# Will this change to a Trainium2 kernel pass its check?

The kernel runs 3 model parts in a row (sdxl, openelm, qwen317) on the 8 cores of one Trainium2 chip. It is written with Tile and Bass and kept as a source tree under src/, which a build step joins into one file. The check builds it, runs it in the instruction-level simulator with the race detector on, and compares the outputs with a reference. The source before the change passes.

## The change

~~~diff
--- a/src/common/pipeline.py
+++ b/src/common/pipeline.py
@@ -107,22 +107,24 @@
     done = {(k.sems.pe, len(banks.ps)): reads, (k.sems.act, n_mt): [*acts, *banks.ps]}
     with k.tc.tile_critical(name="gates", done=done):
         rounds(k, Evacuations(k, banks), 0, hid, tokens, turns, *rest)
-def ups(k, group, reads, first, turns, parts, together):
+def ups(k, group, reads, first, turns, parts):
     hid, tokens, _, *rest = first
     n_mt, acts = len(rest[2]), rest[4]
     chains, act, dve, done = -(-n_mt * tokens // 512), 0, n_mt, {}
-    for tile, args in parts:
+    for tile, _, _, args in parts:
         outs = len(args[0])
         chains, act, dve = chains + outs, act + (outs + 1) // 2, dve + outs // 2
         done[k.sems.act, act], done[k.sems.dve, dve] = [tile], [tile]
-    banks = Banks(k, group, 512)
-    done[k.sems.act, act] += banks.ps
-    done[k.sems.dve, dve] += [hid, *acts, *banks.ps]
+    banks = {name: Banks(k, name, 512) for name in dict.fromkeys([group, *(own for _, own, _, _ in parts)])}
+    all_banks = [ps for own in banks.values() for ps in own.ps]
+    done[k.sems.act, act] += all_banks
+    done[k.sems.dve, dve] += [hid, *acts, *all_banks]
     done[k.sems.pe, chains] = reads
     with k.tc.tile_critical(name="ups", done=done):
-        ev = Evacuations(k, banks)
+        ev = Evacuations(k, banks[group])
         ready = rounds(k, ev, 1, hid, tokens, turns, *rest)
-        for _, args in parts:
+        for _, own, together, args in parts:
+            ev.banks = banks[own]
             down(k, ev, ready, *args, together)
             ready = None
 def products(k, group, reads, part, outs, lhs, rhs, mts, cols, together=1):
--- a/src/qwen317/ffn.py
+++ b/src/qwen317/ffn.py
@@ -6,24 +6,25 @@
     j, m = (n % 4, n // 4) if n < 12 else (4, n - 12) if n < 15 else (5, 0)
     return k.tile(f"q_w{('gate', 'up')[which]}{j}")[:, m, cols]
 TURNS = [[0, 4, 8], [1, 5, 9], [2, 6, 10], [3, 7, 11], [12, 13, 14, 15]]
-def run(k, between):
+def run(k, before, between):
     hT, hid = k.tile("q_hT_all"), k.tile("q_hid")
     rhs = lambda n: hT[:, :, 16 * n : 16 * n + 16]
     acts = [k.tile(f"q_act{n}") for n in range(6)]
     tiles = lambda name: [k.tile(f"q_w{name}{j}") for j in range(6)]
     first = (hid, P, cfg.KT, rhs, lambda i, n, cols: weight(k, i, n, cols), cfg.MTS, ACT.Silu, acts)
+    before()
     pipeline.gates(k, "mm", [k.whole("q_hT_all"), *tiles("gate")], first, TURNS)
+    between()
     parts, downs = [], [[k.tile(f"q_wdown{n}{mt}") for mt in range(6)] for n in range(2)]
     for n, (lo, hi, cols) in enumerate(cfg.PARTS):
         part, count = k.tile(f"q_part{n}"), (hi - lo) // cols
         down = lambda c, mt, n=n, cols=cols: downs[n][mt][:, cols * c : cols * (c + 1)]
-        parts.append((part, ([part[:, c, :] for c in range(count)], lambda mt: hid[:, mt, :], down, len(cfg.MTS), cols), count))
-    pipeline.ups(k, "mm", [k.whole("q_hT_all"), hid, *tiles("up"), *downs[0]], first, TURNS, [parts[0][:2]], parts[0][2])
+        outs = [part[:, c, :] for c in range(count)]
+        parts.append((part, ("mm", "last")[n], (count, 1)[n], (outs, lambda mt: hid[:, mt, :], down, len(cfg.MTS), cols)))
+    pipeline.ups(k, "mm", [k.whole("q_hT_all"), hid, *tiles("up"), *downs[0], *downs[1]], first, TURNS, parts)
     k.nc.gpsimd.tensor_copy(k.tile("q_loaded")[0:1, :], hT[0:1, 0, 0:1])
-    send_part(k, 0)
-    between()
-    pipeline.products(k, "mm", [hid, *downs[1]], parts[1][0], *parts[1][1], parts[1][2])
-    send_part(k, 1)
+    for n in range(2):
+        send_part(k, n)
 def rows_of(n):
     return slice(*(at // 16 for at in cfg.PARTS[n][:2]))
 def send_part(k, n):
--- a/src/schedule.py
+++ b/src/schedule.py
@@ -137,14 +137,10 @@
     warm(k, 4)
 def qwen(k):
     at(k, "q_ffn")
-    k.arena.set_banks(tr=(0, 1), mm=(2, 3, 6, 7), bg=(4, 5), wide=(0, 1), warm=(4,))
+    k.arena.set_banks(tr=(0, 1), mm=(2, 3, 6, 7), bg=(4,), last=(5, 4), wide=(0, 1), warm=(4,))
     ffn.store(k, 0)
-    q_ffn.run(k, lambda: k.exchange.to_first("o_y_all0", k.tile("o_y0")[:]))
+    q_ffn.run(k, lambda: k.exchange.to_first("o_y_all0", k.tile("o_y0")[:]), lambda: second_half(k))
     y2 = q_ffn.begin(k)
-    y1 = o_ffn.begin(k, 1, "bg")
-    o_ffn.total(k, 1, y1)
-    k.nc.vector.tensor_copy(k.tile("o_y1")[:], y1)
-    k.exchange.to_first("o_y_all1", k.tile("o_y1")[:])
     o_ffn.store(k, 0, "s")
     o_ffn.store(k, 1, "a")
     at(k, "q_out")
@@ -153,6 +149,11 @@
     q_ffn.finish(k, 1, y2[1])
     q_ffn.store(k, "      sa")
     q_ffn.store(k, "    pp  ")
+def second_half(k):
+    y1 = o_ffn.begin(k, 1, "bg")
+    o_ffn.total(k, 1, y1)
+    k.nc.vector.tensor_copy(k.tile("o_y1")[:], y1)
+    k.exchange.to_first("o_y_all1", k.tile("o_y1")[:])
 def run_all(tc, ins, outs):
     k = Core(tc, ins, outs)
     with tc.sbuf_pool(name="arena", bufs=1) as sbuf, tc.psum_pool(name="banks", bufs=1) as psum, tc.manual_schedule():
~~~

## Review

No result is printed yet beyond the change itself, which calls before, then gates, then between, then ups. What do the unchanged begin, finish, send_part and store of src/qwen317/ffn.py do?

~~~text
$ cat -n src/qwen317/ffn.py | sed -n '1,80p'
1	from src.common import pipeline
2	from src.common.core import ACT, P
3	from src.qwen317 import config as cfg
4	from src.qwen317.inputs import residual
5	def weight(k, which, n, cols):
6	    j, m = (n % 4, n // 4) if n < 12 else (4, n - 12) if n < 15 else (5, 0)
7	    return k.tile(f"q_w{('gate', 'up')[which]}{j}")[:, m, cols]
8	TURNS = [[0, 4, 8], [1, 5, 9], [2, 6, 10], [3, 7, 11], [12, 13, 14, 15]]
9	def run(k, between):
10	    hT, hid = k.tile("q_hT_all"), k.tile("q_hid")
11	    rhs = lambda n: hT[:, :, 16 * n : 16 * n + 16]
12	    acts = [k.tile(f"q_act{n}") for n in range(6)]
13	    tiles = lambda name: [k.tile(f"q_w{name}{j}") for j in range(6)]
14	    first = (hid, P, cfg.KT, rhs, lambda i, n, cols: weight(k, i, n, cols), cfg.MTS, ACT.Silu, acts)
15	    pipeline.gates(k, "mm", [k.whole("q_hT_all"), *tiles("gate")], first, TURNS)
16	    parts, downs = [], [[k.tile(f"q_wdown{n}{mt}") for mt in range(6)] for n in range(2)]
17	    for n, (lo, hi, cols) in enumerate(cfg.PARTS):
18	        part, count = k.tile(f"q_part{n}"), (hi - lo) // cols
19	        down = lambda c, mt, n=n, cols=cols: downs[n][mt][:, cols * c : cols * (c + 1)]
20	        parts.append((part, ([part[:, c, :] for c in range(count)], lambda mt: hid[:, mt, :], down, len(cfg.MTS), cols), count))
21	    pipeline.ups(k, "mm", [k.whole("q_hT_all"), hid, *tiles("up"), *downs[0]], first, TURNS, [parts[0][:2]], parts[0][2])
22	    k.nc.gpsimd.tensor_copy(k.tile("q_loaded")[0:1, :], hT[0:1, 0, 0:1])
23	    send_part(k, 0)
24	    between()
25	    pipeline.products(k, "mm", [hid, *downs[1]], parts[1][0], *parts[1][1], parts[1][2])
26	    send_part(k, 1)
27	def rows_of(n):
28	    return slice(*(at // 16 for at in cfg.PARTS[n][:2]))
29	def send_part(k, n):
30	    src, dst = k.tile(f"q_part{n}")[:].rearrange("p c n -> p (c n)"), k.tile("q_part_all")[:, slice(*cfg.PARTS[n][:2])]
31	    k.exchange.scatter(("q_part_all", "q_part_all:1")[n], src, "R (S q) c -> S (R q) c", dst=dst)
32	def begin(k):
33	    banks = [k.bank("wide", [P, cfg.PIECE])[rows_of(n)] for n in range(2)]
34	    for n, ps in enumerate(banks):
35	        residual(k, ps, rows_of(n))
36	    return banks
37	def finish(k, n, ps):
38	    rows, got, y = rows_of(n), k.tile("q_part_all"), k.tile("q_y_all")
39	    for j in range(rows.start // 16, rows.stop // 16):
40	        out = ps[j // 2 * 32 - rows.start : j // 2 * 32 - rows.start + 32, :]
41	        k.nc.tensor.matmul(out, k.tile("sum32")[:, j % 2, :], got[:, j * cfg.PIECE : (j + 1) * cfg.PIECE], start=False, stop=j % 2 == 1)
42	    k.nc.vector.tensor_copy(y[rows, 0, :], ps)
43	    k.exchange.to_first(("q_y_all", "q_y_all:1")[n], rows=rows)
44	def store(k, engines):
45	    every, rows = k.tile("q_y_all"), k.outs[2].rearrange("(s q) n -> q s n", s=8)
46	    for j, engine in enumerate(engines):
47	        if engine != " ":
48	            k.store(rows[:, :, j * cfg.PIECE : (j + 1) * cfg.PIECE], every[16 * j : 16 * j + 16, :, :], engine)
~~~

The change moves the second openelm half into the middle of q_ffn.run. What order of stages and which bank groups does src/schedule.py give around the function qwen?

~~~text
$ cat -n src/schedule.py | sed -n '95,172p'
95	    warm(k, 2)
96	    ffn.reduce(k, 1, y1)
97	    ffn.send_out(k, 1)
98	def openelm(k):
99	    at(k, "o_in")
100	    k.nc.gpsimd.memset(k.tile("o_V")[:, :, :, 64:65], 1.0)
101	    o_inputs.run(k)
102	    at(k, "o_qkv")
103	    o_qkv.run(k)
104	    at(k, "o_kv")
105	    o_qkv.share_kv(k)
106	    resume(k, "o_attn", early=True)
107	    o_attn.attend(k)
108	    at(k, "o_wo")
109	    o_attn.project(k)
110	    o_ffn.sums(k)
111	    k.filler.drain()
112	    warm(k, 3)
113	    k.nc.gpsimd.tensor_copy(k.tile("mark")[0:1], k.tile("o_h2T_all0")[0:1, 0, 0:1])
114	    o_attn.share(k, 1)
115	    for half in range(2):
116	        ffn.send_part(k, 0, half)
117	    resume(k, "o_ffn0", behind=k.nc.gpsimd.memset(k.tile("mark")[:], 0.0))
118	    ffn.store(k, 1)
119	    k.exchange.settle(1)
120	    o_ffn.critical(k, 0, "mm")
121	    k.exchange.settle()
122	    k.stream.gate(k.exchange.gates(early=True))
123	    ffn.reduce(k, 0)
124	    ffn.send_out(k, 0)
125	    k.filler.add(o_ffn.background(k, 1, "bg"))
126	    k.filler.take(5)
127	    y1 = o_ffn.begin(k, 0, "wide")
128	    at(k, "o_red0")
129	    o_ffn.total(k, 0, y1)
130	    at(k, "q_in")
131	    k.nc.gpsimd.memset(k.tile("o_y_all0")[:, 0, 0:1], 0.0)
132	    q_inputs.run(k, y1)
133	    k.exchange.settle()
134	    k.stream.gate(k.exchange.gates(early=True))
135	    k.filler.drain()
136	    o_ffn.send_parts(k, 1)
137	    warm(k, 4)
138	def qwen(k):
139	    at(k, "q_ffn")
140	    k.arena.set_banks(tr=(0, 1), mm=(2, 3, 6, 7), bg=(4, 5), wide=(0, 1), warm=(4,))
141	    ffn.store(k, 0)
142	    q_ffn.run(k, lambda: k.exchange.to_first("o_y_all0", k.tile("o_y0")[:]))
143	    y2 = q_ffn.begin(k)
144	    y1 = o_ffn.begin(k, 1, "bg")
145	    o_ffn.total(k, 1, y1)
146	    k.nc.vector.tensor_copy(k.tile("o_y1")[:], y1)
147	    k.exchange.to_first("o_y_all1", k.tile("o_y1")[:])
148	    o_ffn.store(k, 0, "s")
149	    o_ffn.store(k, 1, "a")
150	    at(k, "q_out")
151	    q_ffn.finish(k, 0, y2[0])
152	    q_ffn.store(k, "sasa    ")
153	    q_ffn.finish(k, 1, y2[1])
154	    q_ffn.store(k, "      sa")
155	    q_ffn.store(k, "    pp  ")
156	def run_all(tc, ins, outs):
157	    k = Core(tc, ins, outs)
158	    with tc.sbuf_pool(name="arena", bufs=1) as sbuf, tc.psum_pool(name="banks", bufs=1) as psum, tc.manual_schedule():
159	        k.arena = Arena(sbuf, psum, REGIONS + o_plan.REGIONS + q_plan.REGIONS, USES + o_plan.USES + q_plan.USES)
160	        loads = {**load.weights(k), **o_load.weights(k), **q_load.weights(k)}
161	        k.stream = Stream(k, [(name, loads[name]) for name in LOADS])
162	        k.exchange, k.filler, k.sems = Exchange(k), Filler(), Sems(k)
163	        sdxl(k)
164	        openelm(k)
165	        qwen(k)
166	        k.exchange.close()
~~~

The listings show that run computes the second part with products on mm and then sends it. Hazards: a done key overwritten, exchange order. Where are q_wdown, q_part, PARTS, MTS and PIECE set?

~~~text
$ grep -rnE 'q_wdown|q_part|PARTS|MTS|PIECE|q_loaded|q_wup|q_wgate' src
src/qwen317/config.py:5:MTS = range(0, HID, 128)
src/qwen317/config.py:6:PIECE = WIDTH // 8
src/qwen317/config.py:7:PARTS = [(0, 1536, 512), (1536, 2048, 256)]
src/qwen317/plan.py:2:from src.qwen317.config import PARTS
src/qwen317/plan.py:10:    *[region(f"q_wdown{n}{m}", [hi - lo], BF16, ("q_in", "q_ffn")[n], "q_ffn", "q_ffn") for n, (lo, hi, _) in enumerate(PARTS) for m in range(6)],
src/qwen317/plan.py:18:    region("q_loaded", [1], BF16, "q_ffn", "q_ffn"),
src/qwen317/plan.py:19:    *[region(f"q_part{n}", [(hi - lo) // cols, cols], BF16, "q_ffn", "end") for n, (lo, hi, cols) in enumerate(PARTS)],
src/qwen317/plan.py:23:    use("q_part_all", "x_a", [2048], "q_in", "q_out"),
src/qwen317/ffn.py:14:    first = (hid, P, cfg.KT, rhs, lambda i, n, cols: weight(k, i, n, cols), cfg.MTS, ACT.Silu, acts)
src/qwen317/ffn.py:16:    parts, downs = [], [[k.tile(f"q_wdown{n}{mt}") for mt in range(6)] for n in range(2)]
src/qwen317/ffn.py:17:    for n, (lo, hi, cols) in enumerate(cfg.PARTS):
src/qwen317/ffn.py:18:        part, count = k.tile(f"q_part{n}"), (hi - lo) // cols
src/qwen317/ffn.py:20:        parts.append((part, ([part[:, c, :] for c in range(count)], lambda mt: hid[:, mt, :], down, len(cfg.MTS), cols), count))
src/qwen317/ffn.py:22:    k.nc.gpsimd.tensor_copy(k.tile("q_loaded")[0:1, :], hT[0:1, 0, 0:1])
src/qwen317/ffn.py:28:    return slice(*(at // 16 for at in cfg.PARTS[n][:2]))
src/qwen317/ffn.py:30:    src, dst = k.tile(f"q_part{n}")[:].rearrange("p c n -> p (c n)"), k.tile("q_part_all")[:, slice(*cfg.PARTS[n][:2])]
src/qwen317/ffn.py:31:    k.exchange.scatter(("q_part_all", "q_part_all:1")[n], src, "R (S q) c -> S (R q) c", dst=dst)
src/qwen317/ffn.py:33:    banks = [k.bank("wide", [P, cfg.PIECE])[rows_of(n)] for n in range(2)]
src/qwen317/ffn.py:38:    rows, got, y = rows_of(n), k.tile("q_part_all"), k.tile("q_y_all")
src/qwen317/ffn.py:41:        k.nc.tensor.matmul(out, k.tile("sum32")[:, j % 2, :], got[:, j * cfg.PIECE : (j + 1) * cfg.PIECE], start=False, stop=j % 2 == 1)
src/qwen317/ffn.py:48:            k.store(rows[:, :, j * cfg.PIECE : (j + 1) * cfg.PIECE], every[16 * j : 16 * j + 16, :, :], engine)
src/qwen317/load.py:1:from src.qwen317.config import PARTS
src/qwen317/load.py:9:    for n, (lo, hi, _) in enumerate(PARTS):
src/qwen317/load.py:11:            out[f"q_wdown{n}{m}"] = [(whole, w("down")[128 * m : 128 * (m + 1), lo:hi])]
src/schedule.py:27:    *[f"q_wgate{j}" for j in range(6)], *[f"q_wup{j}" for j in range(6)], *[f"q_wdown{n}{m}" for n in range(2) for m in range(6)],
src/common/stream.py:7:    "s_wckv", "s_wcq01", "s_wco00", "s_wco10", "s_wup0", "o_wo1", "o_wo2", "o_wup0", "o_wup1", "q_wgate0", "q_wgate1",
src/common/stream.py:8:    "q_wgate2", "q_wgate3",
src/common/stream.py:9:], 800) | dict.fromkeys(["s_wcq11", "s_wup1", "o_wdown1", "o_wo0", "o_wgate0", "o_wdown0", "q_wgate4"], 400)
src/common/exchange.py:5:PIECES = {"s_kv_peer": 2, "s_op_all": 2, "s_part_all1": 2, "s_part_all0": 2, "q_part_all": 2, "q_y_all": 2}
src/common/exchange.py:8:    ["s_h3T_all10", "o_kvT_all", "o_part_all0", "q_part_all"], ["s_h3T_all11", "q_part_all:1"],
src/common/exchange.py:18:        names = [f"{u.name}:{n}" if n else u.name for u in uses for n in range(PIECES.get(u.name, 1))] + [*more]
src/openelm/config.py:6:PIECE = WIDTH // 4
src/openelm/config.py:9:MTS = [0, 128, 256, 320]
src/openelm/inputs.py:16:        k.nc.tensor.matmul(ps[32 * j : 32 * j + 32, col : col + n], lhs, y[:, at : at + n], start=col == 0, stop=last and col + n == cfg.PIECE)
src/openelm/inputs.py:18:    ps = k.bank("wide", [128, cfg.PIECE])
src/openelm/inputs.py:21:    rms_split(k, h[:], ps[:], cfg.EPS, cfg.WIDTH, [(k.sums[32], slice(0, cfg.PIECE))], "o_rms1", k.tile("o_row_g_a")[:], meanwhile=lambda: k.filler.take(1))
src/openelm/attn.py:37:    out = k.bank("wide", [P, cfg.PIECE])
src/openelm/attn.py:47:            rhs = k.tile(f"o_wo{t // 2}")[:, t % 2, cfg.PIECE * j : cfg.PIECE * (j + 1)]
src/openelm/attn.py:50:    rms_split(k, h2[:], out[:], cfg.EPS, cfg.WIDTH, [(k.sums[32], slice(0, cfg.PIECE))], "o_rms2", k.tile("o_row_g_m")[:], meanwhile=lambda: k.filler.take(1))
src/openelm/ffn.py:9:    down = lambda c, mt: k.tile(f"o_wdown{mt // 2}")[:, mt % 2, cfg.PIECE * c : cfg.PIECE * (c + 1)]
(44 lines in all)
~~~

src/qwen317/config.py line 7 gives part 0 three outputs and part 1 two, so the done keys advance to act 2 then 3 and dve 7 then 8 without colliding. Which functions do the files of src define, those of sdxl first?

~~~text
$ grep -rnE 'def |^class ' src
src/main.py:5:def input_shard_spec():
src/main.py:7:def tile_stack_sdxl_openelm_qwen317_kernel(tc, ins, outs):
src/sdxl/selfattn.py:7:def scores(k, n):
src/sdxl/selfattn.py:21:def turn(k, u):
src/sdxl/selfattn.py:26:def mix(k, u, outs):
src/sdxl/selfattn.py:32:def finish(k, par, outs):
src/sdxl/selfattn.py:37:def lines(k, par):
src/sdxl/selfattn.py:42:def products(k, par, cs):
src/sdxl/selfattn.py:46:def send(k, par):
src/sdxl/selfattn.py:49:def attend(k):
src/sdxl/ckv.py:4:def prepare(k):
src/sdxl/ckv.py:12:def project(k):
src/sdxl/ckv.py:17:def share(k):
src/sdxl/ckv.py:20:def values(k):
src/sdxl/ckv.py:24:def flatten(k):
src/sdxl/ckv.py:28:def turn(k, half):
src/sdxl/crossattn.py:7:def queries(k):
src/sdxl/crossattn.py:17:def scores(k, s):
src/sdxl/crossattn.py:28:def turn(k, s):
src/sdxl/crossattn.py:33:def mix(k, s):
src/sdxl/crossattn.py:43:def attend(k):
src/sdxl/plan.py:4:def region(name, shape, dtype, first, last, load=None):
src/sdxl/plan.py:6:def use(name, buffer, shape, first, last, at=0):
src/sdxl/ffn.py:8:def norm_and_gather(k):
src/sdxl/ffn.py:21:def hidden(k, par, half=None):
src/sdxl/ffn.py:29:def down(k, par, half):
src/sdxl/ffn.py:34:def critical(k, banks):
src/sdxl/ffn.py:42:def send_part(k, par, half):
src/sdxl/ffn.py:46:def begin(k, par, group, more=True):
src/sdxl/ffn.py:53:def keep(k, par, ps):
src/sdxl/ffn.py:55:def reduce(k, par, ps=None):
src/sdxl/ffn.py:66:def send_out(k, par):
src/sdxl/ffn.py:68:def store(k, par, engines="s"):
src/sdxl/ffn.py:75:def background(k, par, banks):
src/sdxl/load.py:5:def x_tiles(k):
src/sdxl/load.py:8:def own_half_rows(k):
src/sdxl/load.py:12:def own_rows(k):
src/sdxl/load.py:13:    def ends(rank):
src/sdxl/load.py:18:def columns(k):
src/sdxl/load.py:21:def blocked(ap, m):
(207 lines in all)
~~~

How does Core cache tiles, and how does it give whole and banks?

~~~text
$ cat -n src/common/core.py | sed -n '1,50p'
1	from concourse import mybir
2	BF16, F32 = mybir.dt.bfloat16, mybir.dt.float32
3	ACT = mybir.ActivationFunctionType
4	ALU = mybir.AluOpType
5	X = mybir.AxisListType.X
6	P = 128
7	CORES = 8
8	class Core:
9	    def __init__(self, tc, ins, outs):
10	        self.tc, self.nc, self.ins, self.outs = tc, tc.nc, ins, outs
11	        self.tiles, self.index = {}, {}
12	        self.queues = {"s": self.nc.sync, "a": self.nc.scalar, "p": self.nc.gpsimd}
13	    def tile(self, name):
14	        self.arena.check(name)
15	        use = self.arena.uses.get(name)
16	        if use:
17	            return use.view(self.tile(use.buffer))
18	        if name not in self.tiles:
19	            self.tiles[name] = self.arena.tile(name)
20	        return self.tiles[name]
21	    def whole(self, name):
22	        self.arena.check(name)
23	        return self.tile(self.arena.uses[name].buffer if name in self.arena.uses else name)
24	    def bank(self, group, shape, dtype=F32):
25	        return self.arena.bank(group, shape, dtype)
26	    def find_index(self, engine):
27	        self.index[engine] = self.queues[engine].partition_id()
28	    def store(self, out, in_, engine="s"):
29	        self.queues[engine].dma_start(out=out, in_=in_, cond=self.index[engine] == 0)
30	    def copy(self, engine, out, in_):
31	        return (self.nc.scalar.copy if engine == "a" else self.nc.vector.tensor_copy)(out, in_)
~~~

Core caches a tile by name and a bank is a fresh tile at each call. Which semaphores, channel lists and orders does the exchange use, now that the sends change order?

~~~text
$ cat -n src/common/exchange.py | sed -n '1,80p'
1	from concourse import mybir
2	from concourse.replica_groups import get_cc_xor_peer_info
3	from src.common.core import CORES
4	GROUPS = [list(range(CORES))]
5	PIECES = {"s_kv_peer": 2, "s_op_all": 2, "s_part_all1": 2, "s_part_all0": 2, "q_part_all": 2, "q_y_all": 2}
6	CHAINS = [
7	    ["s_op_all", "s_part_all1", "o_h2T_all0", "q_hT_all"], ["s_op_all:1", "s_part_all1:1"],
8	    ["s_h3T_all10", "o_kvT_all", "o_part_all0", "q_part_all"], ["s_h3T_all11", "q_part_all:1"],
9	]
10	class Flight:
11	    def __init__(self, sem):
12	        self.sem, self.inc, self.srcs, self.sent = sem, 0, [], None
13	class Exchange:
14	    def __init__(self, k):
15	        self.k, self.block, self.cc, self.sems, self.flying, self.count, self.arrivals = k, None, None, {}, [], 0, []
16	    def open(self, more=(), flights=3):
17	        uses = self.k.arena.uses.values()
18	        names = [f"{u.name}:{n}" if n else u.name for u in uses for n in range(PIECES.get(u.name, 1))] + [*more]
19	        slot = {name: chain[0] for chain in CHAINS for name in chain}
20	        slots = list(dict.fromkeys(slot.get(name, name) for name in names))
21	        tiles = [self.k.tile(n) for n in dict.fromkeys([*(u.buffer for u in uses), *more])]
22	        self.block = self.k.tc.collective(replica_groups=GROUPS, shared_outs=[t[:] for t in tiles], sems=len(slots) + flights)
23	        self.cc = self.block.__enter__()
24	        sems = dict(zip(slots, self.cc.sems))
25	        self.sems, self.ring = {name: sems[slot.get(name, name)] for name in names}, list(self.cc.sems[len(slots) :])
26	    def flight(self, fresh):
27	        if fresh or not self.flying:
28	            new = Flight(self.ring[self.count % len(self.ring)])
29	            assert all(old.sem is not new.sem for old in self.flying), "too many flights at once"
30	            self.flying.append(new)
31	            self.count += 1
32	        return self.flying[-1]
33	    def settle(self, count=None):
34	        now, self.flying = (self.flying, []) if count is None else (self.flying[:count], self.flying[count:])
35	        for flight in now:
36	            for src in flight.srcs:
37	                name = next(n for n, t in self.k.tiles.items() if t.tensor.name == src.tensor.name)
38	                assert self.k.arena.regions[name].last >= self.k.arena.now, f"{name} is gone, its packets may not be"
39	            flight.sent = self.cc.wait_inc(flight.sem, flight.inc, acquire_for_writing=flight.srcs, block_collective=True)
40	    def gates(self, early=False):
41	        waits, self.arrivals = self.arrivals, []
42	        sent = list({id(w): w for w in (flight.sent or arrival for flight, arrival in waits)}.values())
43	        return sent, sent if early else [arrival for _, arrival in waits]
44	    def close(self):
45	        self.settle()
46	        self.block.__exit__(None, None, None)
47	    def _broadcast(self, name, src, dst, critical, fresh, **form):
48	        dst, flight = self.k.tile(name)[:] if dst is None else dst, self.flight(fresh)
49	        inc = self.cc.remote_dma_broadcast_einops(dst, src, remote_sem=self.sems[name], local_sem=flight.sem, **form)
50	        self._announce(name, inc, flight, self.k.nc.gpsimd.remote_dma_broadcast_local_sem_inc, [src], dst, critical)
51	    def _announce(self, name, inc, flight, local_inc, srcs, dst, critical=True):
52	        flight.inc += local_inc
53	        flight.srcs += srcs
54	        arrival = self.cc.wait_inc(self.sems[name], inc, acquire=[dst])
55	        if critical:
56	            self.arrivals.append((flight, arrival))
57	    def gather(self, name, src, pattern, dst=None, critical=True, fresh=False):
58	        self._broadcast(name, src, dst, critical, fresh, repeat=pattern)
59	    def scatter(self, name, src, pattern, dst=None, critical=True, fresh=False):
60	        self._broadcast(name, src, dst, critical, fresh, rearrange=pattern)
61	    def swap(self, pieces):
62	        flight = self.flight(False)
63	        for arm in self.k.tc.SwitchCoreId([mybir.EngineType.Pool], n=128):
64	            peer = get_cc_xor_peer_info(arm.logical, 1)
65	            engines = bin(peer.peer_dma_mask).count("1")
66	            for name, _, _, ends in pieces:
67	                dst, src = ends(arm.logical % CORES)
68	                self.cc.remote_dma(dst, src, remote_sem=self.sems[name], local_sem=flight.sem, pid=peer.peer_pid, routing_id=peer.peer_routing_id, dma_engine_mask=peer.peer_dma_mask)
69	        for name, dst, srcs, _ in pieces:
70	            self._announce(name, engines, flight, engines, srcs, dst, False)
71	    def to_first(self, name, src=None, rows=None):
72	        dst, sem = self.k.tile(name.split(":")[0])[rows or slice(0, src.shape[0])], self.sems[name]
73	        src, own = dst[:, 0, :] if src is None else src, src is None
74	        for arm in self.k.tc.SwitchCoreId([mybir.EngineType.Pool], n=128):
75	            rank = arm.logical % CORES
76	            if rank:
77	                peer = get_cc_xor_peer_info(arm.logical, rank)
78	                self.cc.remote_dma(dst[:, rank, :], src, remote_sem=sem, pid=peer.peer_pid, routing_id=peer.peer_routing_id, dma_engine_mask=peer.peer_dma_mask)
79	            else:
80	                peers = [get_cc_xor_peer_info(arm.logical + r, r) for r in range(1, CORES)]
~~~

src/common/exchange.py lines 71 to 80 send to the first core from the Pool engine with no handshake shown, so arrival of o_y_all0 and o_y_all1 earlier is a remote overwrite hazard. Which uses share their buffers, and when, in all families?

~~~text
$ grep -rnE 'use\(|"x_|ORDER =|o_y|"mark"|o_part|o_y_all' src
src/sdxl/plan.py:6:def use(name, buffer, shape, first, last, at=0):
src/sdxl/plan.py:12:    region("mark", [1], F32, "start", "end"),
src/sdxl/plan.py:90:BUFFERS = [region(name, [n], BF16, "start", "end") for name, n in (("x_a", 3072), ("x_b", 3072), ("x_c", 2560), ("x_d", 3072), ("x_e", 3072), ("x_f", 2560), ("x_g", 3072))]
src/sdxl/plan.py:93:    use("s_kv_peer", "x_f", [1418], "start", "s_attn"),
src/sdxl/plan.py:94:    use("s_op_all", "x_a", [2, 1280], "start", "s_oproj"),
src/sdxl/plan.py:95:    use("s_ckv_all", "x_b", [8, 2, 160], "start", "s_cattn"),
src/sdxl/plan.py:96:    *[use(f"s_h3T_all1{half}", ("x_d", "x_e")[half], [8, 160], "s_oproj", "s_ffn1") for half in range(2)],
src/sdxl/plan.py:97:    use("s_h3T_all0", "x_c", [8, 320], "s_oproj", "o_wo"),
src/sdxl/plan.py:98:    use("s_part_all1", "x_a", [2, 1280], "s_cq", "s_red1"),
src/sdxl/plan.py:99:    use("s_part_all0", "x_b", [2, 1280], "s_co", "q_in"),
src/sdxl/plan.py:100:    use("s_y_all1", "x_g", [8, 320], "s_oproj", "o_red0"),
src/sdxl/plan.py:101:    use("s_y_all0", "x_f", [8, 320], "o_wo", "end"),
src/sdxl/oproj.py:40:ORDER = [(j, m) for m in range(5) for j in range(2)]
src/qwen317/inputs.py:22:    y = k.tile("o_y0")
src/qwen317/inputs.py:34:    nc, y, h, w = k.nc, k.tile("o_y0")[:], k.tile("q_h")[:], k.tile("q_weigh")
src/qwen317/plan.py:22:    use("q_hT_all", "x_c", [8, 256], "o_ffn0", "q_ffn"),
src/qwen317/plan.py:23:    use("q_part_all", "x_a", [2048], "q_in", "q_out"),
src/qwen317/plan.py:24:    use("q_y_all", "x_c", [8, 256], "q_out", "end"),
src/schedule.py:57:    k.stream.gate([[k.nc.gpsimd.memset(k.tile("mark")[:], 0.0)]])
src/schedule.py:64:    issued = k.nc.gpsimd.memset(k.tile("mark")[:], 0.0)
src/schedule.py:113:    k.nc.gpsimd.tensor_copy(k.tile("mark")[0:1], k.tile("o_h2T_all0")[0:1, 0, 0:1])
src/schedule.py:117:    resume(k, "o_ffn0", behind=k.nc.gpsimd.memset(k.tile("mark")[:], 0.0))
src/schedule.py:131:    k.nc.gpsimd.memset(k.tile("o_y_all0")[:, 0, 0:1], 0.0)
src/schedule.py:142:    q_ffn.run(k, lambda: k.exchange.to_first("o_y_all0", k.tile("o_y0")[:]))
src/schedule.py:146:    k.nc.vector.tensor_copy(k.tile("o_y1")[:], y1)
src/schedule.py:147:    k.exchange.to_first("o_y_all1", k.tile("o_y1")[:])
src/common/stages.py:1:ORDER = [
src/common/exchange.py:8:    ["s_h3T_all10", "o_kvT_all", "o_part_all0", "q_part_all"], ["s_h3T_all11", "q_part_all:1"],
src/openelm/plan.py:49:    region("o_part0", [4, 384], BF16, "o_ffn0", "o_red0"),
src/openelm/plan.py:50:    region("o_part1", [4, 384], BF16, "o_ffn0", "q_out"),
src/openelm/plan.py:51:    region("o_y0", [192], BF16, "o_red0", "q_out"),
src/openelm/plan.py:52:    region("o_y1", [192], BF16, "q_ffn", "end"),
src/openelm/plan.py:56:    use("o_kvT_all", "x_d", [8, 96], "s_red1", "o_attn"),
src/openelm/plan.py:57:    use("o_h2T_all0", "x_e", [8, 192], "s_red1", "o_ffn0"),
src/openelm/plan.py:58:    use("o_h2T_all1", "x_d", [8, 192], "s_red1", "q_in", 1536),
src/openelm/plan.py:59:    use("o_part_all0", "x_a", [1536], "o_in", "o_red0"),
src/openelm/plan.py:60:    use("o_part_all1", "x_d", [1536], "o_wo", "q_ffn"),
src/openelm/plan.py:61:    use("o_y_all0", "x_g", [8, 192], "q_in", "end"),
src/openelm/plan.py:62:    use("o_y_all1", "x_e", [8, 192], "q_ffn", "end"),
src/openelm/ffn.py:6:    hT, hid, part = k.tile(f"o_h2T_all{half}"), k.tile(f"o_hid{half}"), k.tile(f"o_part{half}")
(45 lines in all)
~~~

o_y_all0 follows s_y_all1 in x_g and o_y_all1 follows o_h2T_all0 in x_e; line 131 of src/schedule.py touches o_y_all0 before the q_hT exchange is settled. Which library lines define wait_inc and remote_dma of the collective block?

~~~text
$ grep -rnE 'def (wait_inc|remote_dma|collective|tile_critical|manual_schedule)\b' lib/concourse
(library or docs, not printed)
~~~

The grep pointed to lib/concourse/tile.py lines 727 and 1108. On which engine does wait_inc wait, and what does it acquire?

~~~text
$ cat -n lib/concourse/tile.py | sed -n '727,800p'
(library or docs, not printed)
~~~

The library text says that wait_inc on one of the block's own semaphores, without block_collective, executes nothing itself, while later accesses to the acquired buffer wait for the arrivals. The q_loaded copy is such an access on Pool, and it now follows the o_y_all0 send. What do send_parts, total and begin of src/openelm/ffn.py put on Pool?

~~~text
$ cat -n src/openelm/ffn.py | sed -n '1,60p'
1	from src.common import mlp, pipeline
2	from src.common.core import ACT, P
3	from src.common.linear import chain
4	from src.openelm import config as cfg
5	def parts(k, half):
6	    hT, hid, part = k.tile(f"o_h2T_all{half}"), k.tile(f"o_hid{half}"), k.tile(f"o_part{half}")
7	    rhs = lambda n: hT[:, :, 16 * n : 16 * n + 16]
8	    weight = lambda i, n, cols: k.tile(f"o_w{('gate', 'up')[i]}{n % 4 // 2}")[:, n % 2, n // 4, cols]
9	    down = lambda c, mt: k.tile(f"o_wdown{mt // 2}")[:, mt % 2, cfg.PIECE * c : cfg.PIECE * (c + 1)]
10	    acts = [k.tile(f"o_act{n}") for n in range(4)]
11	    first = (hid, P, cfg.KT, rhs, weight, cfg.MTS, ACT.Silu, acts)
12	    return first, ([part[:, j, :] for j in range(4)], lambda mt: hid[:, mt, :], down, 4, cfg.PIECE)
13	def critical(k, half, banks):
14	    first, second = parts(k, half)
15	    reads = [k.whole(n) for n in (f"o_h2T_all{half}", f"o_hid{half}", *(f"o_w{n}{j}" for n in ("gate", "up", "down") for j in range(2)))]
16	    pipeline.mlp(k, banks, reads, first[0], first[7], [first], [(k.tile(f"o_part{half}"), 0, second)])
17	    send_parts(k, half)
18	def background(k, half, banks):
19	    first, second = parts(k, half)
20	    yield from mlp.hidden(k, banks, *first)
21	    yield from mlp.down(k, banks, *second)
22	def send_parts(k, half):
23	    part = k.tile(f"o_part{half}")[:].rearrange("p j c -> p (j c)")
24	    k.exchange.scatter(f"o_part_all{half}", part, "R (S q) c -> S (R q) c", critical=half == 0)
25	def begin(k, half, group):
26	    ps, x1 = k.bank(group, [P, cfg.OUT]), k.tile("o_x1")
27	    for i in range(2):
28	        k.nc.tensor.matmul(ps[:], k.tile("o_pick")[:, 2 * half + i, :], x1[:, i * cfg.OUT : (i + 1) * cfg.OUT], start=i == 0, stop=False)
29	    return ps[:]
30	def total(k, half, ps):
31	    got, sums = k.tile(f"o_part_all{half}"), k.tile("o_sum")
32	    chain(k.nc, ps, ((sums[:, j, :], got[:, j * cfg.OUT : (j + 1) * cfg.OUT]) for j in range(8)), first=False)
33	def sums(k):
34	    out = k.tile("o_sum")
35	    k.nc.gpsimd.memset(out[:], 0.0)
36	    for j in range(8):
37	        k.nc.gpsimd.tensor_copy(out[:, j, :].rearrange("p (q j) -> p j q", j=8)[:, j], k.tile("sum32")[:, 0, 0:16])
38	def store(k, half, engine="s"):
39	    rows = k.outs[1].rearrange("(h s q) (j c) -> h (q j) s c", h=2, s=8, j=8)
40	    k.store(rows[half], k.tile(f"o_y_all{half}")[:], engine)
~~~

o_ffn puts only its scatter on Pool in send_parts. How does src/sdxl/ffn.py store s_y_all1 out of x_g, by which queue, and on which core?

~~~text
$ cat -n src/sdxl/ffn.py | sed -n '34,85p'
34	def critical(k, banks):
35	    names = ["s_h3T_all10", "s_h3T_all11", "s_hid1", *(f"s_w{n}{j}" for n in ("gate", "up", "down") for j in range(2))]
36	    firsts = [hidden(k, 1, half) for half in range(2)]
37	    parts = [(k.tile(f"s_part1{half}"), half, down(k, 1, half)) for half in range(2)]
38	    pipeline.mlp(k, banks, [k.whole(n) for n in dict.fromkeys(names)], k.tile("s_hid1"), [k.tile(f"s_act{n}") for n in range(5)], firsts, parts)
39	    for half in range(2):
40	        send_part(k, 1, half)
41	    k.exchange.settle()
42	def send_part(k, par, half):
43	    name = (f"s_part_all{par}", f"s_part_all{par}:1")[half]
44	    dst, src = k.tile(f"s_part_all{par}")[:, half, :], k.tile(f"s_part{par}{half}")[:].rearrange("p j c -> p (j c)")
45	    k.exchange.scatter(name, src, "R (S q) c -> S (R q) c", dst=dst, critical=par == 1, fresh=half == 0)
46	def begin(k, par, group, more=True):
47	    ps, x2, row = k.bank(group, [P, cfg.QUARTER]), k.tile("s_x2"), bias_row(k, "sdxl_b_down")
48	    for jj in range(2):
49	        k.nc.tensor.matmul(ps[:], k.spread[:, 2 * par + jj, :], x2[:, jj * 320 : (jj + 1) * 320], start=jj == 0, stop=False)
50	    for j4 in range(4):
51	        k.nc.tensor.matmul(ps[32 * j4 : 32 * j4 + 32, :], k.ones[0:1, 0:32], row[:, j4 * 320 : (j4 + 1) * 320], start=False, stop=not more)
52	    return ps
53	def keep(k, par, ps):
54	    k.nc.scalar.copy(k.tile(f"s_begun{par}")[:], ps[:])
55	def reduce(k, par, ps=None):
56	    got, y, begun = k.tile(f"s_part_all{par}"), k.tile(f"s_y{par}"), ps is not None
57	    ps = ps if begun else k.bank("wide", [P, cfg.QUARTER])
58	    for half in range(2):
59	        for j4 in range(4):
60	            rhs = got[:, half, j4 * 320 : (j4 + 1) * 320]
61	            k.nc.tensor.matmul(ps[32 * j4 : 32 * j4 + 32, :], k.tile("sum32")[:, half, :], rhs, start=half == 0 and not begun, stop=half == 1)
62	    if begun:
63	        k.nc.vector.tensor_copy(y[:], ps[:])
64	    else:
65	        k.nc.vector.tensor_add(y[:], ps[:], k.tile(f"s_begun{par}")[:])
66	def send_out(k, par):
67	    k.exchange.to_first(f"s_y_all{par}", k.tile(f"s_y{par}")[:])
68	def store(k, par, engines="s"):
69	    every = k.tile(f"s_y_all{par}")
70	    rows = k.outs[0].rearrange("(h s q r) n -> r h q s n", h=2, s=8, r=2)
71	    for j4 in range(4):
72	        for half in range(2):
73	            at = 32 * j4 + 16 * half
74	            k.store(rows[par, half, :, :, j4 * 320 : (j4 + 1) * 320], every[at : at + 16, :, :], engines[half % len(engines)])
75	def background(k, par, banks):
76	    yield from mlp.hidden(k, banks, *hidden(k, par))
77	    for half in range(2):
78	        yield from mlp.down(k, banks, *down(k, par, half))
~~~

The store of s_y_all1 reads x_g by sync DMAs on rank 0 only. Which lines of all of src mention q_hT_all or gpsimd?

~~~text
$ grep -rnE 'q_hT_all|gpsimd' src
src/sdxl/ckv.py:25:    k.nc.gpsimd.memset(k.tile("s_Vc")[:, :, 64:65], 1.0)
src/sdxl/load.py:11:    return [lambda h=h: k.nc.gpsimd.dma_start(out=own[32 * h : 32 * h + 32, :], in_=rows, cond=k.index["p"] % 2 == h) for h in range(2)]
src/sdxl/qkv.py:12:    k.nc.gpsimd.memset(keys(kv)[64:128, 2, :], 0.0)
src/sdxl/qkv.py:13:    k.nc.gpsimd.memset(values(kv)[:, :, :, 64:65], 1.0)
src/qwen317/inputs.py:17:    k.nc.gpsimd.memset(k.tile("q_place")[:], 0.0)
src/qwen317/inputs.py:20:            k.nc.gpsimd.tensor_copy(k.tile("q_place")[:, n, 16 * to : 16 * to + 16], block(k, frm))
src/qwen317/inputs.py:44:    k.exchange.gather("q_hT_all", hT[:].rearrange("p n q -> p (n q)"), "R p c -> S p R c")
src/qwen317/plan.py:22:    use("q_hT_all", "x_c", [8, 256], "o_ffn0", "q_ffn"),
src/qwen317/ffn.py:10:    hT, hid = k.tile("q_hT_all"), k.tile("q_hid")
src/qwen317/ffn.py:15:    pipeline.gates(k, "mm", [k.whole("q_hT_all"), *tiles("gate")], first, TURNS)
src/qwen317/ffn.py:21:    pipeline.ups(k, "mm", [k.whole("q_hT_all"), hid, *tiles("up"), *downs[0]], first, TURNS, [parts[0][:2]], parts[0][2])
src/qwen317/ffn.py:22:    k.nc.gpsimd.tensor_copy(k.tile("q_loaded")[0:1, :], hT[0:1, 0, 0:1])
src/schedule.py:46:    k.nc.gpsimd.tensor_copy(k.tile("s_cols32")[:], k.tile("s_cols")[:])
src/schedule.py:57:    k.stream.gate([[k.nc.gpsimd.memset(k.tile("mark")[:], 0.0)]])
src/schedule.py:64:    issued = k.nc.gpsimd.memset(k.tile("mark")[:], 0.0)
src/schedule.py:100:    k.nc.gpsimd.memset(k.tile("o_V")[:, :, :, 64:65], 1.0)
src/schedule.py:113:    k.nc.gpsimd.tensor_copy(k.tile("mark")[0:1], k.tile("o_h2T_all0")[0:1, 0, 0:1])
src/schedule.py:117:    resume(k, "o_ffn0", behind=k.nc.gpsimd.memset(k.tile("mark")[:], 0.0))
src/schedule.py:131:    k.nc.gpsimd.memset(k.tile("o_y_all0")[:, 0, 0:1], 0.0)
src/common/core.py:12:        self.queues = {"s": self.nc.sync, "a": self.nc.scalar, "p": self.nc.gpsimd}
src/common/consts.py:9:    nc.gpsimd.memset(k.minus_half[:], -0.5)
src/common/consts.py:10:    nc.gpsimd.memset(k.zeros[:], 0.0)
src/common/consts.py:11:    nc.gpsimd.memset(k.ones[0:1, :], 1.0)
src/common/consts.py:12:    nc.gpsimd.memset(k.ones32[0:1, :], 1.0)
src/common/consts.py:13:    nc.gpsimd.memset(k.eps_row[0:1, 0:1], 0.0)
src/common/consts.py:14:    nc.gpsimd.memset(k.eps_row[0:1, 1:2], eps)
src/common/consts.py:16:    nc.gpsimd.tensor_copy(k.tile("regroup")[0:64, :].rearrange("p (h r q) -> p h q r", h=2, r=2), view(k.ident))
src/common/consts.py:18:        nc.gpsimd.memset(k.tile(name)[:], 0.0)
src/common/consts.py:45:        nc.gpsimd.memset(t, 0.0)
src/common/exchange.py:7:    ["s_op_all", "s_part_all1", "o_h2T_all0", "q_hT_all"], ["s_op_all:1", "s_part_all1:1"],
src/common/exchange.py:50:        self._announce(name, inc, flight, self.k.nc.gpsimd.remote_dma_broadcast_local_sem_inc, [src], dst, critical)
src/common/exchange.py:82:                    self.k.nc.gpsimd.tensor_copy(dst[:, 0, :], src)
src/common/norms.py:8:    k.nc.gpsimd.tensor_tensor(out=out, in0=out, in1=k.minus_half[:], op=ALU.pow)
src/common/norms.py:20:    nc.gpsimd.tensor_tensor(out=rstd, in0=d, in1=k.minus_half[:], op=ALU.pow)
src/common/norms.py:40:    nc.gpsimd.tensor_tensor(out=rstd, in0=rstd, in1=k.minus_half[rows], op=ALU.pow)
src/openelm/attn.py:17:    nc.gpsimd.tensor_copy(vT[64:128, :, :].rearrange("p u (r n) -> p r u n", n=32), got)
src/openelm/ffn.py:35:    k.nc.gpsimd.memset(out[:], 0.0)
src/openelm/ffn.py:37:        k.nc.gpsimd.tensor_copy(out[:, j, :].rearrange("p (q j) -> p j q", j=8)[:, j], k.tile("sum32")[:, 0, 0:16])
src/openelm/load.py:12:    return [copy(k, k.tile("o_qtok")[:], own[bass.ds(k.index["p"], 1), :].rearrange("a p -> p a"), k.nc.gpsimd)]
src/openelm/load.py:15:    nc.gpsimd.iota(ktok[:], [[16, 8], [128, 2], [1, 16]], base=0, channel_multiplier=0, allow_small_or_imprecise_dtypes=True)
(44 lines in all)
~~~

The grep over src shows the copy into q_loaded as the one gpsimd instruction that names q_hT_all after its gather. The new o_y_all0 send therefore precedes that fence. Does the check report a race on x_g of the first core?

## Verdict

1. The change sends o_y_all0 before gates, runs second_half between gates and ups, and merges both down parts into ups.
2. Counts: PARTS gives three and two outputs, so the done keys are act 2 and 3, dve 7 and 8, and PE 2+3+2=7. None collide. Part 1 follows part 0 on PE.
3. Blocking: second_half needs o_part_all1, sent before q_ffn. Its wait_inc, on the block's own semaphore and without block_collective, executes nothing itself, so deadlock is unlikely.
4. x_c: both q_part scatters still wait for the evacuations of ups, which follow PE's reads of q_hT_all, so q_y_all stays fenced.
5. x_g: on the first core, sync DMAs of ffn.store(k, 1) at schedule.py line 118 read s_y_all1. The memset at line 131 waits for them, then q_hT is gathered. A peer that has received q_hT from the first core is safe to write o_y_all0. Before, its Pool waited through the q_loaded copy and the q_part0 scatter.
6. Now to_first reads only o_y0, which needs o_part_all0, sent before line 131. settle at line 133 awaits own sends, not arrivals. Nothing read orders the peer's write after the store's read. This weighs most: a data race. Whether the store's completion is ordered earlier in some other way remains unproved, but no line read shows it.

Forecast: data race.

## The check

~~~text
tile_stack_sdxl_openelm_qwen317.py: 37 modules, 1780 lines
E   concourse.bass_interp.WorkerRaceCondition: Worker process crashed during simulation: 1 (exit code 1)
E   Worker 1 raised bass_rust.RaceCondition: Multi-core race on x_g_142: prior op issued by core 0, current op issued by core 3 (detected on core 0)
E   WRITE(x_g_142) without proper synchronization with prior op READ(x_g_142) that updates DMAHW4_88 to 16, but this WRITE only waited on DMAHW4_88 >= 0. The prior op is SDMA packets on HWDGE queue of SP (qSPDynamicHW) engines 0,1,2,3,4,5,6,7,8,9,10,11,12,13,14,15 (#74 on engine 0).
E   Prior Instruction I-2756 :  SP DMACopy wait:S[collective_10_88]>=80 out=[dt.bfloat16@out_0_set:R[SP_tmp_8540][[2560, 16], [40960, 8], [1, 320]], R64[SP_bcreg1_lo:SP_bcreg1_hi]] in=[dt.bfloat16@x_g_142_set:[[3072, 16], [320, 8], [1, 320]], R64[SP_bcreg1_lo:SP_bcreg1_hi]] queue=qSPDynamicHW mode=Copy oob_is_err=False cce_op=AluOpType.bypass single_packet=False ant_dge_precooked=True  update:S[DMAHW4_88]+=16 layer=timed_kernel
E   Current Instruction I-3407 :  PL RemoteDMAHostgenTriggerAnt wait:S[monotonic_255]>=R[Pool_monotonic_255_cnt] out=[dt.bfloat16@x_g_142_set+576:[[3072, 128], [1, 192]]] in=[dt.bfloat16@o_y0_3186_set:[[192, 128], [1, 192]]] local_sem_update=SyncUpdate(sync_type='semaphore', id=161, ant_name='DMAHOSTGEN3_88', update_mode='sem-add-imm', update_value=16, update_reg=None) dma_engine_masks=[65535] alu_ops=[0] n_srcs=[1] n_dsts=[1] dst_core_ids=[4] dst_routing_ids=[0] dst_write_sems=[130] dst_write_sem_names=['collective_14_88'] src_core_ids=[256] src_read_sems=[256] src_read_sem_names=['']  layer=timed_kernel
E   Prior READ AP: PhysicalAccessPattern(ap=[[3072, 16], [320, 8], [1, 320]], offset=0, dtype=dt.bfloat16, dynamic_ap_info=None, memref='x_g_142', memsetref='x_g_142_set', shape_register=None, bass_ap=None)
E   Current WRITE AP: PhysicalAccessPattern(ap=[[3072, 128], [1, 192]], offset=576, dtype=dt.bfloat16, dynamic_ap_info=None, memref='x_g_142', memsetref='x_g_142_set', shape_register=None, bass_ap=None)
E   Shadow view of prior READ:1743
E   Shadow view of current WRITE:1923
E   Prior Instruction Traceback:
E     File "test_sim_stack_sdxl_openelm_qwen317.py", line 1161, in test_tile_stack_sdxl_openelm_qwen317
E       _rtest()
E     File "test_sim_stack_sdxl_openelm_qwen317.py", line 867, in test_tile_stack_sdxl_openelm_qwen317
E       _ret = tile_stack_sdxl_openelm_qwen317_kernel(tc, ins, outs)
E     File "src/main.py:8, in tile_stack_sdxl_openelm_qwen317_kernel
E       schedule__run_all(tc, ins, outs)
E     File "src/schedule.py:165, in schedule__run_all
E       schedule__openelm(k)
E     File "src/schedule.py:118, in schedule__openelm
E       sdxl_ffn__store(k, 1)
E     File "src/sdxl/ffn.py:74, in sdxl_ffn__store
E       k.store(rows[par, half, :, :, j4 * 320 : (j4 + 1) * 320], every[at : at + 16, :, :], engines[half % len(engines)])
E     File "src/common/core.py:29, in store
E       self.queues[engine].dma_start(out=out, in_=in_, cond=self.index[engine] == 0)
E   Current Instruction Traceback:
E     File "test_sim_stack_sdxl_openelm_qwen317.py", line 1161, in test_tile_stack_sdxl_openelm_qwen317
E       _rtest()
E     File "test_sim_stack_sdxl_openelm_qwen317.py", line 867, in test_tile_stack_sdxl_openelm_qwen317
E       _ret = tile_stack_sdxl_openelm_qwen317_kernel(tc, ins, outs)
E     File "src/main.py:8, in tile_stack_sdxl_openelm_qwen317_kernel
E       schedule__run_all(tc, ins, outs)
E     File "src/schedule.py:166, in schedule__run_all
E       schedule__qwen(k)
E     File "src/schedule.py:142, in schedule__qwen
E       qwen317_ffn__run(k, lambda: k.exchange.to_first("o_y_all0", k.tile("o_y0")[:]), lambda: schedule__second_half(k))
E     File "src/qwen317/ffn.py:15, in qwen317_ffn__run
E       before()
E     File "src/schedule.py:142, in <lambda>
E       qwen317_ffn__run(k, lambda: k.exchange.to_first("o_y_all0", k.tile("o_y0")[:]), lambda: schedule__second_half(k))
E     File "src/common/exchange.py:78, in to_first
E       self.cc.remote_dma(dst[:, rank, :], src, remote_sem=sem, pid=peer.peer_pid, routing_id=peer.peer_routing_id, dma_engine_mask=peer.peer_dma_mask)
E     File "concourse/tile.py", line 1128, in remote_dma
1 failed
~~~

## Finding the cause

The check answered yes: core 3's write of o_y_all0 in x_g races with the line 118 store on core 0. An earlier copy into q_loaded would fence it if Pool keeps source order. Where do the library stubs say what manual_schedule does with the traced order?

~~~text
$ grep -rnE 'manual_schedule|program order|traced order|trace order' lib/concourse/tile_rust.pyi
(library or docs, not printed)
~~~

The grep pointed to lib/concourse/tile_rust.pyi line 667 for manual_schedule and did not yet state its ordering. Does its text keep the traced order of instructions on one engine, as a Pool read before a send requires?

~~~text
$ cat -n lib/concourse/tile_rust.pyi | sed -n '667,700p'
(library or docs, not printed)
~~~

Those lines declare manual_schedule with no text on ordering, so the question stays open. Which pages of docs describe it and the order in which one engine then runs its instructions?

~~~text
$ grep -rnE manual_schedule docs
(library or docs, not printed)
~~~

docs/trainium-docs/programming-models/02-tile.md line 184 answers the question: in this region, opened without engines=, each engine issues in the written order, while Tile adds the data waits; line 208 says that the default scheduler keeps the order and that correctness is not to rest on it. Does moving the q_loaded copy ahead of the o_y_all0 send remove the race on x_g?

The message names core 3's RemoteDMA write of o_y_all0 into x_g of core 0, against core 0's SP DMA read of s_y_all1 from src/schedule.py line 118. On core 0 the memset at line 131 follows that read, and the q_hT gather follows the memset on Pool. A peer's Pool knows this once it has awaited q_hT, which the copy into q_loaded in src/qwen317/ffn.py does. The change's line before(), placed ahead of gates, sends o_y_all0 before that copy, needing only o_y0. Moving the copy ahead of before() restores the order, as Pool issues in the written order here; gates, which comes next, reads the same q_hT_all.

~~~diff
--- a/src/qwen317/ffn.py
+++ b/src/qwen317/ffn.py
@@ -12,6 +12,7 @@
     acts = [k.tile(f"q_act{n}") for n in range(6)]
     tiles = lambda name: [k.tile(f"q_w{name}{j}") for j in range(6)]
     first = (hid, P, cfg.KT, rhs, lambda i, n, cols: weight(k, i, n, cols), cfg.MTS, ACT.Silu, acts)
+    k.nc.gpsimd.tensor_copy(k.tile("q_loaded")[0:1, :], hT[0:1, 0, 0:1])
     before()
     pipeline.gates(k, "mm", [k.whole("q_hT_all"), *tiles("gate")], first, TURNS)
     between()
@@ -22,7 +23,6 @@
         outs = [part[:, c, :] for c in range(count)]
         parts.append((part, ("mm", "last")[n], (count, 1)[n], (outs, lambda mt: hid[:, mt, :], down, len(cfg.MTS), cols)))
     pipeline.ups(k, "mm", [k.whole("q_hT_all"), hid, *tiles("up"), *downs[0], *downs[1]], first, TURNS, parts)
-    k.nc.gpsimd.tensor_copy(k.tile("q_loaded")[0:1, :], hT[0:1, 0, 0:1])
     for n in range(2):
         send_part(k, n)
 def rows_of(n):
~~~

The race on x_g should disappear, because every send of the q_ffn stage now stands behind the awaited q_hT on Pool. The kernel likely passes; the remaining doubt is a further hazard that the first race hid, such as one in the merged ups section.

~~~text
tile_stack_sdxl_openelm_qwen317.py: 37 modules, 1780 lines
Relative error of output 0 in the simulator: 5.028e-03
Relative error of output 1 in the simulator: 6.243e-03
Relative error of output 2 in the simulator: 7.351e-03
1 passed
~~~

The fix was run again with one part left out at a time (lines of the changed kernel):
- src/qwen317/ffn.py:15: needed; without it: E   concourse.bass_interp.WorkerRaceCondition: Worker process crashed during simulation: 1 (exit code 1)
- src/qwen317/ffn.py:25: not needed, the check passes without it.

What is left of the fix, which passes:

~~~diff
--- a/src/qwen317/ffn.py
+++ b/src/qwen317/ffn.py
@@ -12,6 +12,7 @@
     acts = [k.tile(f"q_act{n}") for n in range(6)]
     tiles = lambda name: [k.tile(f"q_w{name}{j}") for j in range(6)]
     first = (hid, P, cfg.KT, rhs, lambda i, n, cols: weight(k, i, n, cols), cfg.MTS, ACT.Silu, acts)
+    k.nc.gpsimd.tensor_copy(k.tile("q_loaded")[0:1, :], hT[0:1, 0, 0:1])
     before()
     pipeline.gates(k, "mm", [k.whole("q_hT_all"), *tiles("gate")], first, TURNS)
     between()
~~~

## Why

On core 0, SP DMAs of ffn.store(k, 1) at src/schedule.py line 118 read s_y_all1 in x_g; the memset of o_y_all0 (line 131) and the gather of q_hT_all come later in the source. A peer whose Pool has read the gathered q_hT_all is behind that store. The change called before(), which sends o_y_all0 into x_g, ahead of the gpsimd copy from q_hT_all into q_loaded, and the detector reported core 3's write against core 0's read. With that copy placed before before(), the check passed; without it, a WorkerRaceCondition was reported, its tile not printed. The runs do not test the memset and the gather separately.

In the first check the o_y_all0 send raced when no gpsimd read of q_hT_all stood ahead of it, and the check passed when such a read did.

Read before the verdict: src/qwen317/ffn.py:1-80, src/schedule.py:95-172, src/common/core.py:1-50, src/common/exchange.py:1-80, lib/concourse/tile.py:727-800, src/openelm/ffn.py:1-60, src/sdxl/ffn.py:34-85.
